# Will this change to a Trainium2 kernel pass its check?

The kernel runs 3 model parts in a row (bertb, ebf, cerebras) on the 8 cores of one Trainium2 chip. It is written with Tile and Bass and kept as a source tree under src/, which a build step joins into one file. The check builds it, runs it in the instruction-level simulator with the race detector on, and compares the outputs with a reference. The source before the change passes.

## The change

~~~diff
--- a/src/bertb/attend_order.py
+++ b/src/bertb/attend_order.py
@@ -45,9 +45,7 @@
         for i in range(N_KEY):
             attend.exponential(k, c, i)
             if i == 0 and c:
-                log = attend.log_sum(k, y, c - 1)
-            if i == 1 and c:
-                attend.mix(k, y, c - 1, attend.inverse(k, y, c - 1, log), read)
+                attend.mix(k, y, c - 1, attend.inverse(k, y, c - 1, attend.log_sum(k, y, c - 1)), read)
             for item in ahead(c, i):
                 if item == (attend.score, 2, 0, 0):
                     y.wait(nc.tensor, queries)
--- a/src/bertb/ffn.py
+++ b/src/bertb/ffn.py
@@ -1,6 +1,6 @@
 from src.bertb import norms
 from src.bertb.config import LOC, WIDE
-from src.bertb.plan import ATT, B_DOWN, B_O, FLOW, PE_END, PE_VEC
+from src.bertb.plan import AFTER, ATT, B_DOWN, B_O, FLOW, PE_END, PE_VEC
 from src.common import hidden, stream, vec
 from src.common.mm import accumulate, cols, pair
 from src.common.types import ACT
@@ -16,10 +16,11 @@
     return [k.arena.bank(bank, 64, 384, row0=64 * b) for b in range(2)]
 def pads(k, y):
     y.wait(k.nc.gpsimd, (k.s.pe, PE_VEC), y.at("pool"))
-    for name in ("recv", "x1T", "hidT"):
+    for name in ("recv", "x1T"):
         y.up("pool", k.nc.gpsimd.memset(k.t[name][:, :, LOC:], 0.0))
-def zero_rows(k, y):
-    return y.up("pool", k.nc.gpsimd.memset(k.t["rows1"][:], 0.0))
+def late_pads(k, y):
+    y.wait(k.nc.gpsimd, (k.s.pe, AFTER["turn", 1, 0]))
+    return [y.up("pool", k.nc.gpsimd.memset(ap, 0.0)) for ap in (k.t["hidT"][:, :, LOC:], k.t["rows1"][:])]
 class Flow:
     def __init__(self, k, y, pads):
         self.k, self.y, self.pads, self.free, self.there, self.bias = k, y, pads, {}, {}, cols(k.t["vec"], column("bertb_b_up"), 24)
@@ -41,8 +42,8 @@
         k.nc.tensor.wait_ge(k.s.first["rows0"], 32)
         rows, m = ((64, 64), (120, 128))[i]
         for b, ps in enumerate(halves(k, i, PROJECT[i])):
-            part = slice(384 * b, 384 * b + 384)
-            accumulate(k.nc, ps, [(t["ident"][0:rows, 0:m], t["own"][0:rows, i, part])], stop=False)
+            accumulate(k.nc, ps, [(t["ident"][0:rows, 0:m], t["own"][0:rows, i, 384 * b : 384 * b + 384])], stop=False)
+        for b, ps in enumerate(halves(k, i, PROJECT[i])):
             accumulate(k.nc, ps, [(t["ones"][:, 0:m], t["rows0"][:, B_O + 384 * b : B_O + 384 * b + 384])], start=False, stop=False)
     def project(self, i):
         k, y, t = self.k, self.y, self.k.t
@@ -63,8 +64,7 @@
         self.there["normed", i] = (norms.norm_a0, norms.norm_a1)[i](k, y)
     def turn(self, i):
         k, y = self.k, self.y
-        there = (norms.turn0, norms.turn1)[i](k, y, self.there["normed", i])
-        self.there["x1T", i] = there if i == 0 else (there,)
+        self.there["x1T", i] = (norms.turn0, norms.turn1)[i](k, y, self.there["normed", i])
         self.free[2] = self.there["x1T", i][0]
         if i:
             self.free |= dict.fromkeys((3, 4, 5), (k.s.att["ex"], ATT["ex"]))
@@ -88,11 +88,13 @@
         m = (64, 128)[i]
         if i:
             k.nc.tensor.wait_ge(k.s.att["mv"], ATT["mv"])
+            self.y.wait(k.nc.tensor, self.late_pads)
         else:
             self.y.wait(k.nc.tensor, self.free[DOWN[0]])
         for b, ps in enumerate(halves(k, i, DOWN[i])):
             accumulate(k.nc, ps, [(t["ones"][:, 0:m], t["rows0"][:, B_DOWN + 384 * b : B_DOWN + 384 * b + 384])], stop=False)
-            for c in range(3):
+        for c in range(3):
+            for b, ps in enumerate(halves(k, i, DOWN[i])):
                 accumulate(k.nc, ps[:, 128 * c : 128 * c + 128], [(t["x1T"][:, 3 * b + c, COLS[i]], t["ident"][:])], start=False, stop=False)
     def down(self, i, h):
         k, y, t = self.k, self.y, self.k.t
@@ -107,8 +109,8 @@
             op = accumulate(k.nc, ps, [(t["hidT"][:, h, COLS[i]], part)], start=False, stop=h == 23)
         if h == 23 or (i == 0 and h % 6 == 5):
             self.there["out", i] = y.up("pe", op)
-    def run(self):
-        k, y = self.k, self.y
+    def run(self, late_pads):
+        k, y, self.late_pads = self.k, self.y, late_pads
         for step, i, h in FLOW[3:]:
             if step in ("project", "turn"):
                 getattr(self, step)(i)
--- a/src/bertb/norms.py
+++ b/src/bertb/norms.py
@@ -27,14 +27,19 @@
 def turn1(k, y, normed):
     nc, t = k.nc, k.t
     gain, bias = cols(t["vec"], column("bertb_g_a"), 6), cols(t["vec"], column("bertb_b_a"), 6)
-    src = lambda c: k.arena.bank16(2, 128, 120, 120 * c)
+    src = lambda c: k.arena.bank16(2 - c // 3, 128, 120, 120 * (c % 3))
     y.wait(nc.tensor, normed)
     for c in range(6):
         op = nc.tensor.transpose(src(c), t["zhat1"][:, 128 * c : 128 * c + 128], t["ident"][0:120, 0:120])
-    y.wait(nc.vector, y.up("pe", op))
+        if c % 3 == 2:
+            y.wait(nc.vector if c == 2 else nc.scalar, y.up("pe", op))
     for c in range(6):
-        y.up("dve", nc.vector.tensor_scalar(t["x1T"][:, c, 64:184], src(c), gain[c], bias[c], ALU.mult, ALU.add))
-    return y.at("dve")
+        out = t["x1T"][:, c, 64:184]
+        if c < 3:
+            y.up("dve", nc.vector.tensor_scalar(out, src(c), gain[c], bias[c], ALU.mult, ALU.add))
+        else:
+            y.up("act", nc.scalar.activation(out=out, in_=src(c), func=ACT.Identity, bias=bias[c], scale=gain[c]))
+    return y.at("dve"), y.at("act")
 def norm_a0(k, y):
     x0 = k.arena.bank(1, 128, 384)
     y.wait(k.nc.vector, y.at("pe"))
--- a/src/bertb/plan.py
+++ b/src/bertb/plan.py
@@ -32,13 +32,13 @@
         ("rinv", [64, 512], F32, 9632),
     ]
     ffn = [
-        ("zhat0", [128, 384], BF16, 15392),
-        ("zhat1", [120, D], BF16, 16896),
-        ("x1T", [128, 6, WIDE], BF16, 18432),
-        ("hidT", [128, 24, WIDE], BF16, 20736),
-        ("tmp0", [128, 384], F32, 15392),
-        ("gm_bm0", [128, 2, 384], BF16, 33024),
-        ("tmp1", [120, D], F32, 29952),
+        ("gm_bm0", [128, 2, 384], BF16, 33856),
+        ("x1T", [128, 6, WIDE], BF16, 35648),
+        ("zhat1", [120, D], BF16, 37952),
+        ("zhat0", [128, 384], BF16, 39488),
+        ("hidT", [128, 24, WIDE], BF16, 40256),
+        ("tmp1", [120, D], F32, 49472),
+        ("tmp0", [128, 384], F32, 62752),
     ]
     return A.table(arena, A.WORK, A.END, first + over_xs + ffn)
 PROJECT_AT, TURN_AT, UP_AT = 5, 14, 16
@@ -56,7 +56,7 @@
 def raises(step, tile, h):
     if step == "down":
         return int(h == 23 if tile else h % 6 == 5)
-    return {"vec": 3, "project": 1, "turn": 2 - tile, "up": 1}[step]
+    return {"vec": 3, "project": 1, "turn": 2, "up": 1}[step]
 PE_PROJECT, PE_ATTEND, PE_VEC = 1, 18, 21
 FLOW, AFTER = flow(), {}
 PE_END = PE_VEC
--- a/src/common/stream.py
+++ b/src/common/stream.py
@@ -8,6 +8,7 @@
     halves: list
     done: int
     third: tuple = ()
+    own: tuple = ()
 def by_chunks(source, k):
     rows = slice(None)
     return [((rows, slice(0, k)), source[:, 0:k]), ((rows, slice(k, None)), source[:, k:])]
@@ -19,11 +20,12 @@
     after: int
     third: tuple
 def place(arena, units):
-    out = {}
+    out, ring = {}, []
     for u, unit in enumerate(units):
         assert len(unit.halves) == 2, unit.name
-        t = arena.place(unit.name, unit.shape, BF16, BASE + u % N_SLOT * SLOT)
-        out[unit.name] = Placed(unit.name, t, u, unit.halves, units[u - N_SLOT].done if u >= N_SLOT else 0, unit.third)
+        offset, after = unit.own or (BASE + len(ring) % N_SLOT * SLOT, ring[-N_SLOT].done if len(ring) >= N_SLOT else 0)
+        ring += [] if unit.own else [unit]
+        out[unit.name] = Placed(unit.name, arena.place(unit.name, unit.shape, BF16, offset), u, unit.halves, after, unit.third)
     return out
 def load(nc, s, units):
     for p in units:
--- a/src/ebf/gate.py
+++ b/src/ebf/gate.py
@@ -18,7 +18,7 @@
         if h % 6 == 0:
             stream.arrived(nc.tensor, s, w)
         if i < 4:
-            nc.tensor.wait_ge(s.dve, n.dve - 6)
+            nc.tensor.wait_ge(s.dve, n.dve - 7)
             nc.tensor.wait_ge(s.act, n.act)
         ps, free = k.arena.bank(i % 4, 128, LOC), (s.act, n.act + i - 3) if i >= 4 else None
         weights = lambda c: w.tensor[:, c, 128 * (h % 6) : 128 * (h % 6) + 128]
--- a/src/ebf/norm_in.py
+++ b/src/ebf/norm_in.py
@@ -1,5 +1,5 @@
 from src.common import norm, transpose
-from src.common.mm import cols, halves, warm
+from src.common.mm import cols, halves
 from src.common.vec import column
 from src.ebf.config import EPS, LOC
 def emit(k, n):
@@ -8,7 +8,6 @@
     nc.vector.wait_ge(s.dve, n.dve)
     norm.stats(nc, s, n.dve, halves(x), t["stat"], LOC, 16, EPS, t["par"])
     norm.apply(nc, s, n.dve + 4, n.pool + 1, t["xhat"][:], x, t["stat"], LOC, 16)
-    warm(k, 5, 8)
     nc.tensor.wait_ge(s.dve, n.dve + 5)
     transpose.to_psum(nc, s, k.arena, t["xhat"], t["ident"], LOC, (0, 1))
     nc.vector.wait_ge(s.pe, n.pe + 1)
--- a/src/ebf/plan.py
+++ b/src/ebf/plan.py
@@ -68,11 +68,14 @@
         window = lambda q: bass.AP(pbpad, pid * -32 + (736 - 256 * (2 - q) + 6 * b * PB), [[1, 40], [PB, 6], [1, D]])
         parts = [(slice(40 * q, 40 * q + 40), window(q)) for q in range(3)]
         return Unit(f"ebf_bias{b}", [LOC, 6, D], parts[0:2], PE_ATTEND + 2 + 4 * b, parts[2])
-    part = lambda b, done: Unit(f"ebf_in{b}", [128, 6, D], by_chunks(w("in", D * b, D * b + D), 3), PE_GATE + done)
+    part = lambda b, done, *own: Unit(f"ebf_in{b}", [128, 6, D], by_chunks(w("in", D * b, D * b + D), 3), PE_GATE + done, (), *own)
+    values, attended = before.PE_VEC, before.AFTER["turn", 1, 0]
     out = [
         Unit("ebf_k", [128, 6, D], by_chunks(w("k", 0, D), 3), PE_KEYS + 7),
-        Unit("ebf_v", [128, 6, D], by_chunks(w("v", 0, D), 3), PE_GATE),
-        part(2, 6), part(3, 12), bias(0), part(0, 19), part(1, 26),
+        part(2, 6, (A.WORK + 15392, values)),
+        part(3, 12, (A.WORK + 24608, values)),
+        Unit("ebf_v", [128, 6, D], by_chunks(w("v", 0, D), 3), PE_GATE, (), (A.WORK + 4608, attended)),
+        bias(0), part(0, 19), part(1, 26),
         Unit("ebf_q", [128, 6, D], by_chunks(w("q", 0, D), 3), PE_SCALE),
         bias(1),
     ]
--- a/src/ebf/taps.py
+++ b/src/ebf/taps.py
@@ -1,6 +1,7 @@
 from src.common.types import ALU
 from src.common.vec import column
 from src.ebf.config import LOC, OWN, own
+from src.ebf.plan import PE_GATE
 def query_bias(k, y):
     b_q = k.t["vec"][:, column("ebf_b_q") : column("ebf_b_q") + 6]
     y.wait(k.nc.vector, y.at("dve"))
@@ -20,6 +21,7 @@
     return n._replace(pool=n.pool + 5)
 def prob_rows(k, n):
     k.nc.gpsimd.wait_ge(k.s.pool, n.pool)
+    k.nc.gpsimd.wait_ge(k.s.pe, PE_GATE + 12)
     k.nc.gpsimd.memset(k.t["prob"][96:128], 0.0).then_inc(k.s.pool, 1)
     k.nc.gpsimd.wait_ge(k.s.pool, n.pool + 1)
     return n._replace(pool=n.pool + 1)
--- a/src/schedule.py
+++ b/src/schedule.py
@@ -66,11 +66,14 @@
     attend_order.emit(k, y, queries, read, flow.beside())
     tables.load(k, tables.GELU)
     mix.send_b(k)
-    exchange.grant(k, "kv_free", pe=bertb_plan.AFTER["turn", 1, 0])
+    hid_pads, rows1 = ffn.late_pads(k, y)
     load.late_sync(k)
-    ebf_load.rows(k, ffn.zero_rows(k, y)[1])
-    stream.load(nc, s, [u for u in k.u.values() if 0 < u.after <= ebf_plan.PE_PROJECT])
-    flow.run()
+    units = [u for u in k.u.values() if 0 < u.after <= ebf_plan.PE_PROJECT]
+    stream.load(nc, s, units[:2])
+    ebf_load.rows(k, rows1[1])
+    nc.sync.wait_ge(s.tx, 48)
+    stream.load(nc, s, units[2:])
+    flow.run(hid_pads)
     n = norms.norm_m1(k, y.n, bertb_plan.AFTER["down", 1, 23])
     return taps.select(k, n)
 def early_loads(k, pid):
@@ -90,12 +93,14 @@
     k.nc.sync.wait_ge(k.s.rx["mix0a"], 16)
     step(10, 11)
 def ebf(k, n, pid):
+    written = n.dve
     n = norm_in.emit(k, n)
+    exchange.grant(k, "kv_free", pe=bertb_plan.PE_END, dve=written)
     n = ebf_project.keys_values(k, n)
     ebf_project.send(k, n)
-    n = taps.prob_rows(k, n)
     n = norms.norm_m0(k, n, bertb_plan.PE_END)
     exchange.grant(k, "hand_free", dve=n.dve)
+    n = taps.prob_rows(k, n)
     n = gate.up(k, n)
     n = ebf_project.queries(k, n)
     queries = n
~~~

## Review

The change moves the bertb feed-forward tiles, gives three ebf weight tiles their own offsets and moves the kv_free grant. What does src/schedule.py order around these steps, on which engines and in which sequence?

~~~text
$ cat -n src/schedule.py | sed -n '1,80p'
1	from contextlib import ExitStack
2	from src.bertb import attend_order, ffn, load, mix, norms, output, project
3	from src.bertb import plan as bertb_plan
4	from src.cerebras import attend as cer_attend
5	from src.cerebras import fold
6	from src.cerebras import load as cer_load
7	from src.cerebras import mlp as cer_mlp
8	from src.cerebras import out as cer_out
9	from src.cerebras import output as cer_output
10	from src.cerebras import plan as cer_plan
11	from src.cerebras import project as cer_project
12	from src.common import arena as A
13	from src.common import consts, exchange, sems, stream, tables, vec
14	from src.common.kernel import Kernel
15	from src.common.tally import Tally
16	from src.common.types import BF16, Counts
17	from src.ebf import attend as ebf_attend
18	from src.ebf import gate, hand, merge, mlp, norm_in, taps
19	from src.ebf import load as ebf_load
20	from src.ebf import output as ebf_output
21	from src.ebf import plan as ebf_plan
22	from src.ebf import project as ebf_project
23	def run(tc, ins, outs):
24	    nc = tc.nc
25	    with ExitStack() as stack:
26	        arena = A.Arena(nc, stack)
27	        t = consts.tensors(arena) | bertb_plan.tensors(arena) | ebf_plan.tensors(arena)
28	        early, late = t | cer_plan.early(arena), cer_plan.tensors(arena)
29	        t = early | late
30	        shapes = {"y0": [1280, 768], "y1": [768, 768], "y1_all": [256, 768], "xpad": [264, 768], "pbpad": [12, ebf_plan.PB]}
31	        dram = {name: nc.dram_tensor(f"{name}_rows", shape, BF16) for name, shape in shapes.items()}
32	        k = Kernel(nc, sems.alloc(tc), t, {}, arena, ins, dram, {})
33	        d0, d1 = k.s.done
34	        first = [x[:] for x in early.values()] + [arena.psum[:]] + [dram[x][:] for x in ("y1", "y1_all", "xpad", "pbpad")]
35	        with tc.tile_critical(name="bertb_ebf", done={(d0, 1): [dram["y0"][:]], (d0, 2): first}):
36	            first_loads(k)
37	            pid = consts.index(k)
38	            k.u.update(stream.place(arena, bertb_plan.units(ins) + ebf_plan.units(ins, dram["pbpad"], pid) + cer_plan.units(ins, pid)))
39	            first += [u.tensor[:] for u in k.u.values()]
40	            n = bertb(k, pid)
41	            n = ebf(k, n, pid)
42	        store(nc, tc, pid, [(outs[0][:, :], dram["y0"][:, :])])
43	        last = [x[:] for name, x in late.items() if name != "y2_all0"] + [t[name][:] for name in cer_plan.FROM_BEFORE]
44	        last += [u.tensor[:] for u in k.u.values() if u.name.startswith("cerebras")] + [arena.psum[:], dram["y1_all"][:]]
45	        with tc.tile_critical(name="cerebras", done={(d1, 1): [dram["y1"][:]], (d1, 2): [t["y2_all0"][:]], (d1, 3): last}):
46	            cerebras(k, n, pid)
47	        pairs = [(outs[2][128 * i : 128 * i + 128, :], t[f"y2_all{i}"][:]) for i in range(2)]
48	        store(nc, tc, pid, [(outs[1][:, :], dram["y1"][:, :])] + pairs)
49	def first_loads(k):
50	    consts.load_id(k.nc, k.s, k.t)
51	    load.first(k)
52	def bertb(k, pid):
53	    nc, s, t = k.nc, k.s, k.t
54	    n = consts.emit(nc, s, Counts(), k.arena, t)
55	    k.regs["half"] = consts.parity(k, n)
56	    early_loads(k, pid)
57	    n = project.frames(k, n)
58	    n = project.emit(k, n)
59	    n = project.half_of_b(k, n)
60	    y = Tally(k, n)
61	    queries = y.at("pool")
62	    ffn.pads(k, y)
63	    flow = ffn.Flow(k, y, y.at("pool"))
64	    read = mix.send_segs(k, y)
65	    mix.send_a(k, y)
66	    attend_order.emit(k, y, queries, read, flow.beside())
67	    tables.load(k, tables.GELU)
68	    mix.send_b(k)
69	    exchange.grant(k, "kv_free", pe=bertb_plan.AFTER["turn", 1, 0])
70	    load.late_sync(k)
71	    ebf_load.rows(k, ffn.zero_rows(k, y)[1])
72	    stream.load(nc, s, [u for u in k.u.values() if 0 < u.after <= ebf_plan.PE_PROJECT])
73	    flow.run()
74	    n = norms.norm_m1(k, y.n, bertb_plan.AFTER["down", 1, 23])
75	    return taps.select(k, n)
76	def early_loads(k, pid):
77	    early = [u for u in k.u.values() if not u.after]
78	    step = lambda lo, hi: stream.load(k.nc, k.s, early[lo:hi])
79	    step(0, 4)
80	    load.rows_sync(k)
~~~

schedule.py showed kv_free granted at line 69 after the turn of tile 1, and weight loads in one call at line 72. Which offsets do bertb tiles have, and what lies in the freed ranges of WORK?

~~~text
$ cat -n src/bertb/plan.py | sed -n '1,80p'
1	from concourse import bass
2	from src.bertb.config import D, HALF, LOC, T, WIDE
3	from src.common import arena as A
4	from src.common.stream import Unit, by_chunks
5	from src.common.types import BF16, F32
6	PAD = T + 8
7	def tensors(arena):
8	    first = [
9	        ("xs", [128, 10, D], BF16, 0),
10	        ("xT", [128, 6, PAD], BF16, 15360),
11	        ("wkqv", [128, 3, 6, 192], BF16, 30816),
12	        ("ka", [128, T], BF16, 42336),
13	        ("kb", [128, T], BF16, 44896),
14	        ("qa", [128, T], BF16, 47456),
15	        ("qbn", [64, PAD], BF16, 50016),
16	        ("qb", [128, 8 * HALF], BF16, 52608),
17	        ("vab", [128, 10, 2, 128], BF16, 54080),
18	        ("recv", [128, 8, WIDE], BF16, 59200),
19	        ("rows0", [128, 2112], BF16, 62272),
20	        ("own", [120, 2, D], BF16, 67136),
21	        ("gm_bm", [120, 2, D], BF16, 70208),
22	        ("pm", [128, 12], F32, 73280),
23	        ("nm", [128, 16], BF16, 73344),
24	        ("bkq", [128, 3], F32, 73376),
25	        ("y0a", [128, 384], BF16, 73568),
26	        ("y0b", [120, D], BF16, 75104),
27	    ]
28	    over_xs = [
29	        ("pt", [128, 4, 512], BF16, 0),
30	        ("mixa", [64, PAD], BF16, 4096),
31	        ("send", [128, 8, LOC], BF16, 6688),
32	        ("rinv", [64, 512], F32, 9632),
33	    ]
34	    ffn = [
35	        ("zhat0", [128, 384], BF16, 15392),
36	        ("zhat1", [120, D], BF16, 16896),
37	        ("x1T", [128, 6, WIDE], BF16, 18432),
38	        ("hidT", [128, 24, WIDE], BF16, 20736),
39	        ("tmp0", [128, 384], F32, 15392),
40	        ("gm_bm0", [128, 2, 384], BF16, 33024),
41	        ("tmp1", [120, D], F32, 29952),
42	    ]
43	    return A.table(arena, A.WORK, A.END, first + over_xs + ffn)
44	PROJECT_AT, TURN_AT, UP_AT = 5, 14, 16
45	BESIDE = 12
46	def flow():
47	    out = [("vec", 1, 0), ("project", 1, 0), ("turn", 1, 0)] + [("up", 1, h) for h in range(24)]
48	    up0 = [("up", 0, h) for h in range(24)]
49	    for h in range(24):
50	        out += [("project", 0, 0)] * (h == PROJECT_AT) + [("turn", 0, 0)] * (h == TURN_AT) + [("down", 1, h)]
51	        if h >= UP_AT:
52	            out += up0[(h - UP_AT) * BESIDE // (24 - UP_AT) : (h - UP_AT + 1) * BESIDE // (24 - UP_AT)]
53	    for h in range(24):
54	        out += up0[BESIDE + h : BESIDE + h + 1] + [("down", 0, h)]
55	    return out
56	def raises(step, tile, h):
57	    if step == "down":
58	        return int(h == 23 if tile else h % 6 == 5)
59	    return {"vec": 3, "project": 1, "turn": 2 - tile, "up": 1}[step]
60	PE_PROJECT, PE_ATTEND, PE_VEC = 1, 18, 21
61	FLOW, AFTER = flow(), {}
62	PE_END = PE_VEC
63	for item in FLOW:
64	    PE_END += raises(*item)
65	    AFTER[item] = PE_END
66	ATT = {"sc": 48, "mx": 48, "nm": 16, "rw": 16, "rc": 5, "st": 50, "ex": 50, "av": 50, "mv": 5}
67	B_KQV, B_O, B_DOWN = 0, 576, 1344
68	def units(ins):
69	    wo, up, down = ins["bertb_w_o"], ins["bertb_w_up"], ins["bertb_w_down"]
70	    lo, hi = slice(0, 64), slice(64, 128)
71	    out = []
72	    for h in range(2):
73	        a = bass.AP(wo, 128 * h * D, [[D, 64], [192 * D, 4], [1, D]])
74	        b = bass.AP(wo, 64 * D, [[D, 64], [192 * D, 4], [1, D]])
75	        out.append(Unit(f"bertb_wo{h}", [128, 4, D], [(lo, a), (hi, b)], AFTER["project", 0, 0]))
76	    for b in range(4):
77	        src = up[:, 768 * b : 768 * b + 768].rearrange("(k p) n -> p k n", p=128)
78	        out.append(Unit(f"bertb_up{b}", [128, 6, 768], by_chunks(src, 3), AFTER["up", 0, 6 * b + 5]))
79	    for b in range(4):
80	        src = down[768 * b : 768 * b + 768, :].rearrange("(k p) n -> p k n", p=128)
~~~

Alongside the bertb plan, where do the ebf tiles lie, what are the PE counts, and in which order do the ebf units stand?

~~~text
$ cat -n src/ebf/plan.py | sed -n '1,80p'
1	from concourse import bass
2	from src.bertb import plan as before
3	from src.common import arena as A
4	from src.common.stream import Unit, by_chunks
5	from src.common.types import BF16, F32
6	from src.ebf.config import D, LOC, MID, OWN
7	PE_NORM = before.PE_END
8	PE_KEYS = PE_NORM + 2
9	PE_GATE = PE_KEYS + 8
10	PE_QUERIES = PE_GATE + 26
11	PE_SCALE = PE_QUERIES + 6
12	PE_ATTEND = PE_SCALE + 1
13	PE_PROJECT = PE_ATTEND + 6
14	PE_MERGE = PE_PROJECT + 9
15	PE_NORM_M = PE_MERGE + 4
16	PE_UP = PE_NORM_M + 3
17	PE_DOWN = PE_UP + 12
18	PE_HAND = PE_DOWN + 1
19	PE_END = PE_HAND + 2
20	B_V, B_MERGE, B_DOWN = 0, 768, 1536
21	PB = 1552
22	def tensors(arena):
23	    diagonals = A.table(arena, A.DIAG, A.WORK, [("dg7", [128, 12, 7, 128], BF16, 0), ("dg3", [128, 12, 3, 128], BF16, 21504)])
24	    return diagonals | A.table(
25	        arena, A.WORK, A.END,
26	        [
27	            ("rows1", [128, 2304], BF16, 0),
28	            ("mixn", [128, D], BF16, 4608),
29	            ("mixT1", [128, 6, LOC], BF16, 6144),
30	            ("aT", [128, 12, LOC], BF16, 9632),
31	            ("uT", [128, 12, LOC], BF16, 12512),
32	            ("cT", [128, 12, LOC], BF16, 15392),
33	            ("sq", [128, 12, LOC], BF16, 18272),
34	            ("mean_g", [128, LOC], F32, 21152),
35	            ("var_g", [LOC, 2], F32, 21632),
36	            ("diag_g", [LOC, LOC], F32, 27840),
37	            ("gated", [128, 12, MID], BF16, 22112),
38	            ("pairT", [128, 12, MID], BF16, 24576),
39	            ("mT", [128, 12, 128], BF16, 15392),
40	            ("ones_f", [128, 128], F32, 74592),
41	            ("prob", [128, 2, D], BF16, 29344),
42	            ("probT", [128, 2, 6, 128], BF16, 32416),
43	            ("key_all", [128, 8, 6, OWN], BF16, 35648),
44	            ("value_all", [128, 6, D], BF16, 44864),
45	            ("xhat", [LOC, D], BF16, 54080),
46	            ("haT", [128, 6, LOC], BF16, 55616),
47	            ("hgT", [128, 6, LOC], BF16, 57056),
48	            ("key_own", [128, 6, OWN], BF16, 58496),
49	            ("value_own", [OWN, D], BF16, 59648),
50	            ("qT", [128, 6, 128], BF16, 61184),
51	            ("x2", [OWN, D], BF16, 65792),
52	            ("xhat2", [OWN, D], BF16, 67328),
53	            ("h2T", [128, 6, OWN], BF16, 68864),
54	            ("hid1T", [128, 12, 128], BF16, 18464),
55	            ("y1", [OWN, D], BF16, 61184),
56	            ("hand_all", [128, 8, 6, 32], BF16, 62720),
57	            ("max_sum", [LOC, 24], F32, 28320),
58	            ("sel", [LOC, 128], BF16, 74336),
59	            ("ha_own", [128, 6, 128], BF16, 68672),
60	            ("xhat3", [32, D], BF16, 54080),
61	            ("hand_own", [128, 6, 32], BF16, 58496),
62	        ],
63	    )
64	def units(ins, pbpad, pid):
65	    w = lambda name, c0, c1: ins[f"ebf_w_{name}"][:, c0:c1].rearrange("(k p) n -> p k n", p=128)
66	    rows = lambda name, r0, r1: ins[f"ebf_w_{name}"][r0:r1, :].rearrange("(k p) n -> p k n", p=128)
67	    def bias(b):
68	        window = lambda q: bass.AP(pbpad, pid * -32 + (736 - 256 * (2 - q) + 6 * b * PB), [[1, 40], [PB, 6], [1, D]])
69	        parts = [(slice(40 * q, 40 * q + 40), window(q)) for q in range(3)]
70	        return Unit(f"ebf_bias{b}", [LOC, 6, D], parts[0:2], PE_ATTEND + 2 + 4 * b, parts[2])
71	    part = lambda b, done: Unit(f"ebf_in{b}", [128, 6, D], by_chunks(w("in", D * b, D * b + D), 3), PE_GATE + done)
72	    out = [
73	        Unit("ebf_k", [128, 6, D], by_chunks(w("k", 0, D), 3), PE_KEYS + 7),
74	        Unit("ebf_v", [128, 6, D], by_chunks(w("v", 0, D), 3), PE_GATE),
75	        part(2, 6), part(3, 12), bias(0), part(0, 19), part(1, 26),
76	        Unit("ebf_q", [128, 6, D], by_chunks(w("q", 0, D), 3), PE_SCALE),
77	        bias(1),
78	    ]
79	    for b in range(2):
80	        out.append(Unit(f"ebf_out{b}", [128, 6, D], by_chunks(rows("out", D * b, D * b + D), 3), PE_PROJECT + 3))
~~~

The plans give tmp0 as 62752 to 64288 inside rows0 (62272 to 66496), ebf_v as 4608 to 13824, in2 as 15392 to 24608 and in3 as 24608 to 33824. Where does the feed-forward flow read rows0 and own, and which waits stand before those matmuls?

~~~text
$ cat -n src/bertb/ffn.py | sed -n '1,80p'
1	from src.bertb import norms
2	from src.bertb.config import LOC, WIDE
3	from src.bertb.plan import ATT, B_DOWN, B_O, FLOW, PE_END, PE_VEC
4	from src.common import hidden, stream, vec
5	from src.common.mm import accumulate, cols, pair
6	from src.common.types import ACT
7	from src.common.vec import column
8	from src.ebf import taps
9	COLS = (slice(0, 64), slice(64, WIDE))
10	TOKENS = (slice(0, 64), slice(64, LOC))
11	PROJECT, UP, DOWN = (1, 0), ((3, 5, 0, 2), (3, 4, 5, 0)), (4, 6)
12	EARLY = 6
13	def halves(k, i, bank):
14	    if i:
15	        return [pair(k.arena, bank, 128)[:, b] for b in range(2)]
16	    return [k.arena.bank(bank, 64, 384, row0=64 * b) for b in range(2)]
17	def pads(k, y):
18	    y.wait(k.nc.gpsimd, (k.s.pe, PE_VEC), y.at("pool"))
19	    for name in ("recv", "x1T", "hidT"):
20	        y.up("pool", k.nc.gpsimd.memset(k.t[name][:, :, LOC:], 0.0))
21	def zero_rows(k, y):
22	    return y.up("pool", k.nc.gpsimd.memset(k.t["rows1"][:], 0.0))
23	class Flow:
24	    def __init__(self, k, y, pads):
25	        self.k, self.y, self.pads, self.free, self.there, self.bias = k, y, pads, {}, {}, cols(k.t["vec"], column("bertb_b_up"), 24)
26	    def beside(self):
27	        k, y = self.k, self.y
28	        out = {35: [self.vec], 37: [lambda: self.residual(1)], 44: [lambda: self.project(1)], 49: [lambda: self.turn(1)]}
29	        for c in range(EARLY):
30	            out.setdefault(36 + c, []).append(lambda c=c: taps.gate(k, y, c, c + 1))
31	        return out
32	    def vec(self):
33	        k, y = self.k, self.y
34	        k.nc.tensor.wait_ge(k.s.att["mx"], ATT["mx"])
35	        y.n = vec.transpose(k.nc, k.s, y.n, k.arena, k.t["vec_rows"], k.t["ident"], k.t["vec"], 2)
36	        self.free[2] = y.at("dve")
37	        taps.query_bias(k, y)
38	    def residual(self, i):
39	        k, t = self.k, self.k.t
40	        k.nc.tensor.wait_ge(k.s.first["own"], 64)
41	        k.nc.tensor.wait_ge(k.s.first["rows0"], 32)
42	        rows, m = ((64, 64), (120, 128))[i]
43	        for b, ps in enumerate(halves(k, i, PROJECT[i])):
44	            part = slice(384 * b, 384 * b + 384)
45	            accumulate(k.nc, ps, [(t["ident"][0:rows, 0:m], t["own"][0:rows, i, part])], stop=False)
46	            accumulate(k.nc, ps, [(t["ones"][:, 0:m], t["rows0"][:, B_O + 384 * b : B_O + 384 * b + 384])], start=False, stop=False)
47	    def project(self, i):
48	        k, y, t = self.k, self.y, self.k.t
49	        wo = [k.u[f"bertb_wo{h}"] for h in range(2)]
50	        if i:
51	            for w in wo:
52	                stream.arrived(k.nc.tensor, k.s, w)
53	            y.wait(k.nc.tensor, self.pads)
54	        else:
55	            self.residual(0)
56	        for sem in (("mix0b", "mix0c"), ("mix0a",))[i]:
57	            k.nc.tensor.wait_ge(k.s.rx[sem], 16)
58	        for r in range(8):
59	            for b, ps in enumerate(halves(k, i, PROJECT[i])):
60	                w = wo[r % 2].tensor[:, r // 2, 384 * b : 384 * b + 384]
61	                op = accumulate(k.nc, ps, [(t["recv"][:, r, COLS[i]], w)], start=False, stop=r == 7)
62	        y.up("pe", op)
63	        self.there["normed", i] = (norms.norm_a0, norms.norm_a1)[i](k, y)
64	    def turn(self, i):
65	        k, y = self.k, self.y
66	        there = (norms.turn0, norms.turn1)[i](k, y, self.there["normed", i])
67	        self.there["x1T", i] = there if i == 0 else (there,)
68	        self.free[2] = self.there["x1T", i][0]
69	        if i:
70	            self.free |= dict.fromkeys((3, 4, 5), (k.s.att["ex"], ATT["ex"]))
71	            self.free[0] = self.there["normed", 1]
72	    def up(self, i, h):
73	        k, y, t = self.k, self.y, self.k.t
74	        w = k.u[f"bertb_up{h // 6}"]
75	        if h == 0:
76	            y.wait(k.nc.tensor, *self.there["x1T", i])
77	        if i and h % 6 == 0:
78	            stream.arrived(k.nc.tensor, k.s, w)
79	        bank = UP[i][h % 4]
80	        ps = k.arena.bank(bank, 128, (64, 120)[i])
~~~

How does the stream place units in ring slots, and what does it wait for before each load?

~~~text
$ cat -n src/common/stream.py | sed -n '1,70p'
1	from typing import NamedTuple
2	from src.common.arena import BASE, N_SLOT, SLOT
3	from src.common.sems import N_LOAD
4	from src.common.types import BF16
5	class Unit(NamedTuple):
6	    name: str
7	    shape: list
8	    halves: list
9	    done: int
10	    third: tuple = ()
11	def by_chunks(source, k):
12	    rows = slice(None)
13	    return [((rows, slice(0, k)), source[:, 0:k]), ((rows, slice(k, None)), source[:, k:])]
14	class Placed(NamedTuple):
15	    name: str
16	    tensor: object
17	    number: int
18	    halves: list
19	    after: int
20	    third: tuple
21	def place(arena, units):
22	    out = {}
23	    for u, unit in enumerate(units):
24	        assert len(unit.halves) == 2, unit.name
25	        t = arena.place(unit.name, unit.shape, BF16, BASE + u % N_SLOT * SLOT)
26	        out[unit.name] = Placed(unit.name, t, u, unit.halves, units[u - N_SLOT].done if u >= N_SLOT else 0, unit.third)
27	    return out
28	def load(nc, s, units):
29	    for p in units:
30	        if p.after:
31	            nc.sync.wait_ge(s.pe, p.after)
32	        if p.number >= N_LOAD:
33	            nc.sync.wait_ge(s.load[p.number % N_LOAD], 32 * (p.number // N_LOAD))
34	        for index, source in p.halves:
35	            nc.sync.dma_start(out=p.tensor[index], in_=source).then_inc(s.load[p.number % N_LOAD], 16)
36	        if p.third:
37	            nc.sync.dma_start(out=p.tensor[p.third[0]], in_=p.third[1]).then_inc(s.first[p.name], 16)
38	def arrived(engine, s, p):
39	    engine.wait_ge(s.load[p.number % N_LOAD], 32 * (p.number // N_LOAD + 1))
40	    if p.third:
41	        engine.wait_ge(s.first[p.name], 16)
~~~

Which reads and writes does gate.up make on the gate weights, aT, uT, cT and sq, and with which counts?

~~~text
$ cat -n src/ebf/gate.py | sed -n '1,80p'
1	from src.common import hidden, stream
2	from src.common.mm import accumulate, cols
3	from src.common.types import ACT, ALU
4	from src.common.vec import column
5	from src.ebf.config import CH, EPS, LOC
6	ORDER = tuple(range(12, 24)) + tuple(range(12))
7	SUM_AT, VAR_AT = 13, 20
8	def up(k, n):
9	    nc, s, t = k.nc, k.s, k.t
10	    bias = cols(t["vec"], column("ebf_b_in"), 24)
11	    for i, h in enumerate(ORDER):
12	        if i == SUM_AT:
13	            sum_channels(k, n)
14	            center(k, n)
15	        if i == VAR_AT:
16	            variance(k, n)
17	        w = k.u[f"ebf_in{h // 6}"]
18	        if h % 6 == 0:
19	            stream.arrived(nc.tensor, s, w)
20	        if i < 4:
21	            nc.tensor.wait_ge(s.dve, n.dve - 6)
22	            nc.tensor.wait_ge(s.act, n.act)
23	        ps, free = k.arena.bank(i % 4, 128, LOC), (s.act, n.act + i - 3) if i >= 4 else None
24	        weights = lambda c: w.tensor[:, c, 128 * (h % 6) : 128 * (h % 6) + 128]
25	        dst = t["uT"][:, h - 12, :] if h >= 12 else t["aT"][:, h, :]
26	        pairs, pe = [(weights(c), t["hgT"][:, c, :]) for c in range(6)], n.pe + i + 1 + (i >= SUM_AT) + (i >= VAR_AT)
27	        hidden.chunk(k, ps, pairs, free, pe, dst, ACT.Gelu_apprx_tanh, bias[h])
28	    return n._replace(pe=n.pe + 26, act=n.act + 24, dve=n.dve + 5, pool=n.pool + 1)
29	def sum_channels(k, n):
30	    k.nc.tensor.wait_ge(k.s.act, n.act + 12)
31	    k.nc.tensor.wait_ge(k.s.dve, n.dve)
32	    ones = k.t["ones"][:, 0:128]
33	    accumulate(k.nc, k.arena.bank(4, 128, LOC), [(ones, k.t["uT"][:, c, :]) for c in range(12)]).then_inc(k.s.pe, 1)
34	def everywhere(stat):
35	    return stat.unsqueeze(1).broadcast_to([128, 12, LOC])
36	def center(k, n):
37	    nc, s, t = k.nc, k.s, k.t
38	    nc.vector.wait_ge(s.pe, n.pe + SUM_AT + 1)
39	    nc.vector.tensor_scalar(t["mean_g"][:], k.arena.bank(4, 128, LOC), 1.0 / CH, None, ALU.mult).then_inc(s.dve, 1)
40	    nc.vector.wait_ge(s.dve, n.dve + 1)
41	    nc.vector.tensor_tensor(t["cT"][:], t["uT"][:], everywhere(t["mean_g"][:]), ALU.subtract).then_inc(s.dve, 1)
42	    nc.vector.wait_ge(s.dve, n.dve + 2)
43	    nc.vector.tensor_tensor(t["sq"][:], t["cT"][:], t["cT"][:], ALU.mult).then_inc(s.dve, 1)
44	def variance(k, n):
45	    nc, s, t = k.nc, k.s, k.t
46	    nc.tensor.wait_ge(s.dve, n.dve + 3)
47	    var = k.arena.bank(5, LOC, 1)
48	    accumulate(nc, var, [(t["sq"][:, c, :], t["ones"][:, 0:1]) for c in range(12)]).then_inc(s.pe, 1)
49	    nc.vector.wait_ge(s.pe, n.pe + VAR_AT + 2)
50	    nc.vector.tensor_scalar(t["var_g"][:, 0:1], var, 1.0 / CH, EPS, ALU.mult, ALU.add).then_inc(s.dve, 1)
51	    nc.gpsimd.wait_ge(s.dve, n.dve + 4)
52	    nc.gpsimd.tensor_tensor(t["var_g"][:, 1:2], t["var_g"][:, 0:1], t["par"][0:LOC, 4:5], ALU.pow).then_inc(s.pool, 1)
53	    nc.vector.wait_ge(s.pool, n.pool + 1)
54	    nc.vector.tensor_scalar(t["diag_g"][:], t["ident"][0:LOC, 0:LOC], t["var_g"][:, 1:2], None, ALU.mult).then_inc(s.dve, 1)
55	def scale(k, n):
56	    nc, s, t = k.nc, k.s, k.t
57	    nc.tensor.wait_ge(s.dve, n.dve)
58	    rstd = k.arena.bank(4, 128, LOC)
59	    accumulate(nc, rstd, [(t["ones_f"][0:LOC, :], t["diag_g"][:])]).then_inc(s.pe, 1)
60	    nc.vector.wait_ge(s.pe, n.pe + 1)
61	    nc.vector.tensor_tensor(t["cT"][:], t["cT"][:], everywhere(rstd), ALU.mult).then_inc(s.dve, 1)
62	    return n._replace(pe=n.pe + 1, dve=n.dve + 1)
63	def gains(k, n):
64	    nc, s, t = k.nc, k.s, k.t
65	    gain, bias = cols(t["vec"], column("ebf_g_s"), 12), cols(t["vec"], column("ebf_b_s"), 12)
66	    nc.vector.wait_ge(s.dve, n.dve)
67	    nc.scalar.wait_ge(s.dve, n.dve)
68	    for c in range(7):
69	        nc.vector.tensor_scalar(t["uT"][:, c, :], t["cT"][:, c, :], gain[c], bias[c], ALU.mult, ALU.add).then_inc(s.dve, 1)
70	    for c in range(7, 12):
71	        nc.scalar.activation(out=t["uT"][:, c, :], in_=t["cT"][:, c, :], func=ACT.Identity, bias=bias[c], scale=gain[c]).then_inc(s.act, 1)
72	    nc.vector.wait_ge(s.dve, n.dve + 7)
73	    nc.vector.wait_ge(s.act, n.act + 5)
74	    for side, edge in ((2, slice(0, 4)), (3, slice(LOC - 4, LOC))):
75	        nc.vector.tensor_scalar(t["uT"][:, :, edge], t["uT"][:, :, edge], t["par"][:, side : side + 1], None, ALU.mult).then_inc(s.dve, 1)
76	    return n._replace(dve=n.dve + 9, act=n.act + 5)
~~~

Open so far: hidT pads (40256 to 49472) over ka, kb and qa; ebf_v over send, mixa and rinv; x1T over wkqv; in2 and in3 over xT; DVE count in gate; queue order. Turn 1 sits in slot 49: what does attention emit after it?

~~~text
$ cat -n src/bertb/attend_order.py | sed -n '1,80p'
1	from src.bertb import attend, project
2	from src.bertb.attend import CHUNKS, N_KEY
3	from src.bertb.config import SEG0, T
4	PIECES = [(c, u, piece) for c in range(len(CHUNKS)) for u in range(len(attend.units(c))) for piece in range(3)]
5	EARLY = 18
6	VALUES = [(c, i) for c in range(3) for i in range(project.CHUNKS[c][1] // 128)]
7	def step(j):
8	    if j < 29:
9	        return (j - EARLY) * 10 // 11
10	    if j < 37:
11	        return 10 + (j - 29) * 10 // 8
12	    return j - 17 if j < 42 else 26 + (j - 42) * 3 // 2
13	def ahead(c, i):
14	    out = [(attend.score, *PIECES[j]) for j in range(EARLY, len(PIECES)) if step(j) == N_KEY * c + i]
15	    if i in (5, 6) and c + 1 < len(CHUNKS):
16	        u = len(attend.units(c + 1))
17	        out += [(attend.turn, c + 1, j) for j in range(u) if (j == u - 1) == (i == 6)]
18	    return out
19	def run(k, item):
20	    item[0](k, *item[1:])
21	    if item[0] is attend.score and item[3] == 2:
22	        attend.negate(k, *item[1:3])
23	def emit(k, y, queries, read, beside):
24	    nc, s, n = k.nc, k.s, y.n
25	    nc.tensor.wait_ge(s.act, n.act)
26	    nc.tensor.wait_ge(s.dve, n.dve)
27	    nc.tensor.wait_ge(s.pool, 12)
28	    nc.scalar.wait_ge(s.pe, n.pe)
29	    nc.vector.wait_ge(s.pe, n.pe)
30	    for edge in (slice(SEG0 - 4, SEG0), slice(T, T + 8)):
31	        nc.vector.memset(k.t["mixa"][:, edge], 0.0)
32	    for j, piece in enumerate(PIECES[:EARLY]):
33	        run(k, (attend.score, *piece))
34	        if j % 2:
35	            project.values(k, n, *VALUES[j // 2])
36	    project.values(k, n, *VALUES[-1])
37	    y.add(pe=3, act=3)
38	    for u in range(4):
39	        attend.turn(k, 0, u)
40	    attend.row_copy(k, 0)
41	    y.wait(nc.tensor, y.at("act"))
42	    for e in range(3):
43	        attend.turned(k, e)
44	    for c in range(len(CHUNKS)):
45	        for i in range(N_KEY):
46	            attend.exponential(k, c, i)
47	            if i == 0 and c:
48	                log = attend.log_sum(k, y, c - 1)
49	            if i == 1 and c:
50	                attend.mix(k, y, c - 1, attend.inverse(k, y, c - 1, log), read)
51	            for item in ahead(c, i):
52	                if item == (attend.score, 2, 0, 0):
53	                    y.wait(nc.tensor, queries)
54	                run(k, item)
55	            if i == 6 and c + 1 < len(CHUNKS):
56	                attend.row_copy(k, c + 1)
57	            attend.product(k, c, i)
58	            if N_KEY * c + i + 3 < N_KEY * len(CHUNKS):
59	                attend.turned(k, N_KEY * c + i + 3)
60	            for step in beside.get(N_KEY * c + i, ()):
61	                step()
62	    attend.mix(k, y, c, attend.inverse(k, y, c, attend.log_sum(k, y, c)), read)
~~~

For the same hazards, which tiles do score, exponential, log_sum and inverse read and write, and on which engine?

~~~text
$ cat -n src/bertb/attend.py | sed -n '1,80p'
1	from concourse import bass
2	from src.bertb.config import T
3	from src.common import softmax
4	from src.common.mm import accumulate
5	from src.common.types import ACT, ALU, AX
6	CHUNKS = (("a", 512, 512), ("a", 1024, 256), ("b", 256, 480), ("a", 0, 512), ("b", 0, 256))
7	KEYS = ((0, 512), (512, 512), (1024, 256))
8	N_KEY = T // 128
9	N_UNIT = sum(-(-q // 128) for _, _, q in CHUNKS)
10	RING = 4
11	def units(c):
12	    _, q0, nq = CHUNKS[c]
13	    return [(q0 + u, min(128, nq - u)) for u in range(0, nq, 128)]
14	def unit0(c):
15	    return sum(len(units(i)) for i in range(c))
16	def mix_bank(c):
17	    return 7 - c % 2
18	def score(k, c, u, piece):
19	    nc, att = k.nc, k.s.att
20	    head, (q, m) = CHUNKS[c][0], units(c)[u]
21	    key, n = KEYS[piece]
22	    j = 3 * (unit0(c) + u) + piece
23	    ps = k.arena.bank(j % 3, m, n)
24	    pair = (k.t[f"q{head}"][:, q : q + m], k.t[f"k{head}"][:, key : key + n])
25	    accumulate(nc, ps, [pair], after=(att["mx"], j - 2) if j >= 3 else None).then_inc(att["sc"], 1)
26	    nc.vector.wait_ge(att["sc"], j + 1)
27	    nc.vector.tensor_reduce(k.t["pm"][0:m, j % 12 : j % 12 + 1], ps, AX.X, ALU.max).then_inc(att["mx"], 1)
28	def negate(k, c, u):
29	    nc, att = k.nc, k.s.att
30	    m, g = units(c)[u][1], unit0(c) + u
31	    nc.vector.wait_ge(att["mx"], 3 * g + 3)
32	    if g >= 8:
33	        nc.vector.wait_ge(att["rw"], g - 7)
34	    softmax.neg_max(nc, k.t["nm"][0:m, g % 8 : g % 8 + 1], k.t["pm"][0:m, 3 * g % 12 : 3 * g % 12 + 3], att["nm"])
35	def turn(k, c, u):
36	    nc, att = k.nc, k.s.att
37	    m, g = units(c)[u][1], unit0(c) + u
38	    nc.tensor.wait_ge(att["nm"], g + 1)
39	    if u == 0 and c >= 2:
40	        nc.tensor.wait_ge(att["mv"], c - 1)
41	    row = k.arena.bank(mix_bank(c), 1, m, 128 * u, row0=64)
42	    nc.tensor.matmul(row, k.t["nm"][0:m, g % 8 : g % 8 + 1], k.t["ident"][0:m, 0:m], start=True, stop=True).then_inc(att["rw"], 1)
43	def row_copy(k, c):
44	    head, q0, nq = CHUNKS[c]
45	    k.nc.scalar.wait_ge(k.s.att["rw"], unit0(c + 1))
46	    k.nc.scalar.copy(k.t[f"q{head}"][64:65, q0 : q0 + nq], k.arena.bank(mix_bank(c), 1, nq, row0=64)).then_inc(k.s.att["rc"], 1)
47	def turned(k, e):
48	    nc, att = k.nc, k.s.att
49	    c, i = e // N_KEY, e % N_KEY
50	    head, q0, nq = CHUNKS[c]
51	    if i == 0:
52	        nc.tensor.wait_ge(att["rc"], c + 1)
53	    keys, queries = k.t[f"k{head}"][:, 128 * i : 128 * i + 128], k.t[f"q{head}"][:, q0 : q0 + nq]
54	    accumulate(nc, k.arena.bank(3 + e % 3, 128, nq), [(keys, queries)], after=(att["ex"], e - 2) if e >= 3 else None).then_inc(att["st"], 1)
55	def exponential(k, c, i):
56	    nc, att = k.nc, k.s.att
57	    nq, e = CHUNKS[c][2], N_KEY * c + i
58	    nc.scalar.wait_ge(att["st"], e + 1)
59	    if e >= RING:
60	        nc.scalar.wait_ge(att["av"], e - RING + 1)
61	    nc.scalar.activation(out=k.t["pt"][:, e % RING, 0:nq], in_=k.arena.bank(3 + e % 3, 128, nq), func=ACT.Exp).then_inc(att["ex"], 1)
62	def product(k, c, i):
63	    nc, att = k.nc, k.s.att
64	    head, _, nq = CHUNKS[c]
65	    e = N_KEY * c + i
66	    values, exps = k.t["vab"][:, i, "ab".index(head), :], k.t["pt"][:, e % RING, 0:nq]
67	    accumulate(
68	        nc, k.arena.bank(mix_bank(c), 128, nq), [(values, exps)], start=i == 0, stop=i == N_KEY - 1, after=(att["ex"], e + 1)
69	    ).then_inc(att["av"], 1)
70	def log_sum(k, y, c):
71	    nc, att, t = k.nc, k.s.att, k.t
72	    nq = CHUNKS[c][2]
73	    nc.scalar.wait_ge(att["av"], N_KEY * (c + 1))
74	    if c:
75	        nc.scalar.wait_ge(att["mv"], c)
76	    return y.up("act", nc.scalar.activation(out=t["rinv"][:, 0:nq], in_=k.arena.bank(mix_bank(c), 64, nq, row0=64), func=ACT.Ln))
77	def inverse(k, y, c, log):
78	    rinv = k.t["rinv"][:, 0 : CHUNKS[c][2]]
79	    y.wait(k.nc.scalar, log)
80	    return y.up("act", k.nc.scalar.activation(out=rinv, in_=rinv, func=ACT.Exp, scale=-1.0))
~~~

The new sync wait is tx 48: which sends raise tx, and which tiles do they read?

~~~text
$ cat -n src/bertb/mix.py | sed -n '1,80p'
1	from src.bertb.config import LOC, SEG0
2	from src.bertb.project import windows
3	from src.common import exchange
4	def send_segs(k, y):
5	    nc, s, t = k.nc, k.s, k.t
6	    nc.gpsimd.wait_ge(s.att["mv"], 2)
7	    y.wait(nc.gpsimd, y.at("pool"))
8	    segs = windows(t["mixa"], SEG0 - 4, 40).rearrange("p (g r) q -> p g r q", g=3)
9	    read = y.up("pool", nc.gpsimd.tensor_copy(t["send"][0:64, :, 64:].rearrange("p r (g q) -> p g r q", g=3), segs))
10	    nc.gpsimd.wait_ge(s.att["mv"], 3)
11	    y.wait(nc.gpsimd, read)
12	    scatter(k, slice(0, 128), slice(64, LOC), "mix0a")
13	    return read
14	def send_a(k, y):
15	    nc, s, t = k.nc, k.s, k.t
16	    nc.gpsimd.wait_ge(s.att["mv"], 4)
17	    y.wait(nc.gpsimd, y.up("pool", nc.gpsimd.tensor_copy(t["send"][0:64, :, 0:64], t["mixa"][:, 0:SEG0].rearrange("p (r q) -> p r q", r=8))))
18	    scatter(k, slice(0, 64), slice(0, 64), "mix0b")
19	def send_b(k):
20	    k.nc.gpsimd.wait_ge(k.s.att["mv"], 5)
21	    scatter(k, slice(64, 128), slice(0, 64), "mix0c")
22	def scatter(k, rows, cols, sem):
23	    exchange.scatter(k, k.t["recv"][rows, :, cols], k.t["send"][rows, :, cols], sem, "R p S f -> S p R f")
~~~

All PE attention work precedes turn 1 in slot 49, and the pool waits for mv 5 before the late pads. For the prefetch order: what does ebf_load.rows load, on which queue, and which waits does it put there?

~~~text
$ cat -n src/ebf/load.py | sed -n '1,60p'
1	from concourse import bass
2	from src.ebf.plan import B_DOWN, B_MERGE, B_V, PB
3	def position_bias(k):
4	    nc, s, pad, pb = k.nc, k.s, k.dram["pbpad"], k.ins["ebf_pos_bias"]
5	    for lo, hi, src in ((4, 1539, 0), (0, 4, 0), (1539, PB, 0)):
6	        nc.sync.dma_start(out=pad[:, lo:hi], in_=pb[:, src : src + hi - lo]).then_inc(s.first["pbpad"], 16)
7	    nc.sync.wait_ge(s.first["pbpad"], 48)
8	def rows(k, pool):
9	    nc, s = k.nc, k.s
10	    nc.sync.wait_ge(s.pool, pool)
11	    for col, name in ((B_V, "ebf_b_v"), (B_MERGE, "ebf_b_merge"), (B_DOWN, "ebf_b_mdown")):
12	        nc.sync.dma_start(out=k.t["rows1"][0:1, col : col + 768], in_=bass.AP(k.ins[name], 0, [[768, 1], [1, 768]])).then_inc(s.first["row1"], 16)
~~~

For the DVE count n.dve - 7 in gate.up: how many DVE increments does norm_m0 make, and which tiles does scale touch?

~~~text
$ cat -n src/bertb/norms.py | sed -n '77,125p'
77	def norm_m0(k, n, pe):
78	    nc, s, t = k.nc, k.s, k.t
79	    ps = k.arena.bank(4, 128, 384)
80	    nc.vector.wait_ge(s.first["bcast0"], 64)
81	    nc.vector.wait_ge(s.pe, pe)
82	    stats0(k, n, ps, False)
83	    nc.vector.wait_ge(s.dve, n.dve + 5)
84	    scale(k, n._replace(dve=n.dve + 5, pool=n.pool + 1), t["tmp0"][:], ps, t["gm_bm0"][:, 0, :], t["stat"][:, 0:16])
85	    rstd = t["stat"][:, norm.RSTD : norm.RSTD + 1]
86	    nc.vector.scalar_tensor_tensor(t["y0a"][:], t["tmp0"][:], rstd, t["gm_bm0"][:, 1, :], ALU.mult, ALU.add).then_inc(s.dve, 1)
87	    return n._replace(dve=n.dve + 7, pool=n.pool + 1)
88	def scale(k, n, tmp, ps, gain, stat):
89	    nc, s = k.nc, k.s
90	    nc.vector.scalar_tensor_tensor(tmp, ps, stat[:, norm.MEAN : norm.MEAN + 1], gain, ALU.subtract, ALU.mult).then_inc(s.dve, 1)
91	    nc.vector.wait_ge(s.dve, n.dve + 1)
92	    nc.vector.wait_ge(s.pool, n.pool)
~~~

For xT and wkqv after PE count 21: what do chunk, values, half_of_b and windows read, and on which engines?

~~~text
$ cat -n src/bertb/project.py | sed -n '80,150p'
80	def chunk(k, y, tiles, c, j, weights=None):
81	    nc, t = k.nc, k.t
82	    lo, size = CHUNKS[c]
83	    g = 2 * c + j
84	    y.wait(nc.tensor, *[tiles[i] for i in range(lo // 128, (lo + size) // 128)], *([weights] if weights else []))
85	    if g >= 4:
86	        y.wait(nc.tensor, *tiles["out"][g - 4])
87	    ps = k.arena.bank(4 + g % 4, 128, size)
88	    there = y.up("pe", accumulate(nc, ps, [(t["wkqv"][:, j, i, 0:128], t["xT"][:, i, lo : lo + size]) for i in range(6)]))
89	    y.wait(nc.vector, there)
90	    y.wait(nc.scalar, there)
91	    bias, a, b = t["bkq"], (t["ka"], t["qa"])[j][0:64, lo : lo + size], (t["kb"], t["qbn"])[j][0:64, lo : lo + size]
92	    second = (0.125, ALU.mult) if j else (None, ALU.bypass)
93	    out = [y.up("dve", nc.vector.tensor_scalar(a, ps[0:64], bias[0:64, j : j + 1], second[0], ALU.add, second[1]))]
94	    scale = 0.125 if j else 1.0
95	    out.append(y.up("act", nc.scalar.activation(out=b, in_=ps[64:128], func=ACT.Identity, bias=bias[64:128, 2 * j : 2 * j + 1], scale=scale)))
96	    tiles.setdefault("out", []).append(out)
97	def values(k, n, c, i):
98	    nc, s, t = k.nc, k.s, k.t
99	    lo, size = CHUNKS[c]
100	    tiles = size // 128
101	    free = (s.act, n.act + 1) if c == 2 and i == 0 else None
102	    ps, first = k.arena.bank(4 + c % 2, 128, 128, 128 * i), lo + 128 * i
103	    accumulate(nc, ps, [(t["xT"][:, j, first : first + 128], t["wkqv"][:, 2, j, 0:128]) for j in range(6)], stop=False, after=free)
104	    op = accumulate(nc, ps, [(t["ones"][:, 0:128], t["rows0"][:, B_KQV + 384 : B_KQV + 512])], start=False)
105	    if i == tiles - 1:
106	        op.then_inc(s.pe, 1)
107	        nc.scalar.wait_ge(s.pe, n.pe + c + 1)
108	        v = k.arena.bank(4 + c % 2, 128, size).rearrange("p (i h c) -> p i h c", i=tiles, h=2)
109	        nc.scalar.copy(t["vab"][:, 4 * c : 4 * c + tiles, :, 0:HEAD], v).then_inc(s.act, 1)
110	def half_of_b(k, n):
111	    nc, s, par = k.nc, k.s, k.t["par"]
112	    nc.gpsimd.wait_ge(s.pool, n.pool)
113	    nc.gpsimd.memset(k.t["qbn"][:, T:], 0.0).then_inc(s.pool, 1)
114	    nc.gpsimd.wait_ge(s.act, n.act)
115	    nc.gpsimd.wait_ge(s.pe, PE_ATTEND)
116	    nc.gpsimd.wait_ge(s.pool, n.pool + 1)
117	    tokens = k.t["qbn"][:, 0:SEG0].rearrange("p (r q) -> p r q", r=8)
118	    halves = k.t["qb"][0:64, :], k.t["send"][0:64].rearrange("p r q -> p (r q)")[:, 0 : 8 * HALF]
119	    for half, out in enumerate(halves):
120	        keep = par[0:64, 1 - half : 2 - half]
121	        first = out[:, 0:256].rearrange("p (r q) -> p r q", r=8)
122	        nc.gpsimd.tensor_scalar(first, tokens[:, :, 32 * half : 32 * half + 32], keep, None, ALU.mult).then_inc(s.pool, 1)
123	        segs = out[:, 256:].rearrange("p (w q) -> p w q", w=24)
124	        nc.gpsimd.tensor_scalar(segs, windows(k.t["qbn"], SEG0 - 4 + 20 * half, 20), keep, None, ALU.mult).then_inc(s.pool, 1)
125	    nc.gpsimd.wait_ge(s.pool, n.pool + 5)
126	    nc.gpsimd.tensor_tensor(halves[0], halves[0], halves[1], ALU.add).then_inc(s.pool, 1)
127	    nc.gpsimd.memset(k.t["send"][64:128], 0.0).then_inc(s.pool, 1)
128	    return n._replace(pool=n.pool + 7)
129	def windows(tensor, first, width):
130	    rows, cols = tensor.shape
131	    return bass.AP(tensor, first, [[cols, rows], [32, 24], [1, width]])
~~~

PE count 21 follows values, and no printed line opened a conflict. The detector's treatment of interleaved columns was not read. Does the check of the changed kernel pass?

## Verdict

1. The change moves feed-forward tiles, gives ebf_v, in2 and in3 places in WORK, splits turn1 over DVE and ACT, and grants kv_free later.
2. in2 and in3 (15392 to 33824) cover xT and part of wkqv. Their loads wait for PE 21, after the values matmuls.
3. ebf_v (4608 to 13824) covers mixa, send and rinv. The rows1 count follows mv 5 on the pool, and tx 48 covers three scatters. aT and uT follow PE_GATE in PE order.
4. hidT (40256 to 49472) covers ka, kb and qa. Turn 1 stands in slot 49 after all score, turned and product matmuls; late_pads wait for it, and down 1 waits for the pads.
5. turn1 now also uses bank 1; up(1,0) waits for both engines before residual(0).
6. tmp0 (62752 to 64288) covers B_O in rows0; norm_m0 waits for PE_END. The key and value ranges cover x1T, hidT and tmp1; the grant waits for PE_END and norm_m1's DVE count.
7. prob_rows waits for twelve gate chunks, which need DVE n.dve - 7 (before norm_m0) and ACT, not later pool work. norm_m0's pool work stands ahead.
8. The ring skips own units while numbers stay in load order. Weighing most is step 4: the pads and ACT writes touch interleaved, disjoint columns, likely accepted; the detector's rule remains unread.

Forecast: passes.

## The check

~~~text
tile_stack_bertb_ebf_cerebras.py: 49 modules, 2281 lines
Relative error of output 0 in the simulator: 3.541e-03
Relative error of output 1 in the simulator: 5.658e-03
Relative error of output 2 in the simulator: 6.468e-03
1 passed
~~~

## What the pass rests on

The changed kernel passed, so the race detector accepted the interleaved pad columns and the orders in the verdict. The question now is whether the tx wait on the sync queue alone separates the load of ebf_v from the scatters that read send.

The new tile ebf_v (WORK+4608 to WORK+13824) covers send (6688 to 9632). The scatters of src/bertb/mix.py read send by remote DMA and raise tx by 16 each at their end. The pool waits for mv 5 before it issues mix0c; the rows1 count, raised later on the pool, shows that the scatters were issued, not that they ended. The sync wait for tx 48 in src/schedule.py guards their source until they end. Without it the load of ebf_v may write send during the last scatter, mix0c, with nothing to order the two, and the kernel should fail with a data race.

~~~diff
--- a/src/schedule.py
+++ b/src/schedule.py
@@ -71,7 +71,6 @@
     units = [u for u in k.u.values() if 0 < u.after <= ebf_plan.PE_PROJECT]
     stream.load(nc, s, units[:2])
     ebf_load.rows(k, rows1[1])
-    nc.sync.wait_ge(s.tx, 48)
     stream.load(nc, s, units[2:])
     flow.run(hid_pads)
     n = norms.norm_m1(k, y.n, bertb_plan.AFTER["down", 1, 23])
~~~

Data race: the race detector should report a RaceCondition between the sync DMA write of ebf_v and the remote DMA read of send on a core; the build itself should succeed.

~~~text
tile_stack_bertb_ebf_cerebras.py: 49 modules, 2280 lines
E   concourse.bass_interp.WorkerRaceCondition: Worker process crashed during simulation: 1 (exit code 1), 3 (exit code 1), 4 (exit code 1), 5 (exit code 1), 6 (exit code 1), 7 (exit code 1), 8 (exit code 1)
E   Worker 1 raised bass_rust.RaceCondition: Single-core race (core 0)
E   WRITE(timed_kernel/ebf_v_231) without proper synchronization with prior op READ(timed_kernel/send_124) that updates tx to 16, but this WRITE only waited on tx >= 0. The prior op reads the source of core 0's remote-DMA group 0: 4 of 8 directions arrived; core 0 semaphore 145: arrival value 2, this WRITE is ordered after 16; core 3 semaphore 145: arrival value 4, this WRITE is ordered after 0; core 5 semaphore 145: arrival value 6, this WRITE is ordered after 0; core 2 semaphore 145: arrival value 6, this WRITE is ordered after 0 (semaphore values counted in increments since the start of the program). The current op is SDMA packets on HWDGE queue of SP (qSPDynamicHW) engines 0,1,2,3,4,5,6,7,8,9,10,11,12,13,14,15 (#84 on engine 0).
E   Prior Instruction I-583 :  PL RemoteDMABroadcastHostgenTriggerAnt out=[dt.bfloat16@timed_kernel/recv_113_set+64:[[1536, 128], [192, 8], [1, 120]]] in=[dt.bfloat16@timed_kernel/send_124_set+64:[[1472, 128], [184, 8], [1, 120]]] contiguous_bytes=240 remote_sem=145 remote_sem_name=rx_mix0a local_sem_update=SyncUpdate(sync_type='semaphore', id=167, ant_name='tx', update_mode='sem-add-imm', update_value=16, update_reg=None) src_stride_d=368 src_stride_i=262144 src_stride_j=0 dst_stride_s=384 dst_stride_i=262144 dst_stride_j=0 dim_i=128 dim_j=1 dst_shared=False cce=0 cce_dtype=0 replica_group_size=8 port_peer_only=False  layer=timed_kernel
E   Current Instruction I-1282 :  SP DMACopy wait:S[load5]>=32 out=[dt.bfloat16@timed_kernel/ebf_v_231_set:[[4608, 128], [768, 3], [1, 768]]] in=[dt.bfloat16@ebf_w_v_set:[[768, 128], [98304, 3], [1, 768]]] queue=qSPDynamicHW mode=Copy oob_is_err=True cce_op=AluOpType.bypass single_packet=False ant_dge_precooked=True  update:S[load5]+=16 layer=timed_kernel
E   Prior READ AP: PhysicalAccessPattern(ap=[[1472, 128], [1, 120]], offset=64, dtype=dt.bfloat16, dynamic_ap_info=None, memref='timed_kernel/send_124', memsetref='timed_kernel/send_124_set', shape_register=None, bass_ap=None)
E   Current WRITE AP: PhysicalAccessPattern(ap=[[4608, 128], [768, 3], [1, 768]], offset=0, dtype=dt.bfloat16, dynamic_ap_info=None, memref='timed_kernel/ebf_v_231', memsetref='timed_kernel/ebf_v_231_set', shape_register=None, bass_ap=None)
E   Shadow view of prior READ:518
E   Shadow view of current WRITE:841
E   Prior Instruction Traceback:
E     File "test_sim_stack_bertb_ebf_cerebras.py", line 1161, in test_tile_stack_bertb_ebf_cerebras
E       _rtest()
E     File "test_sim_stack_bertb_ebf_cerebras.py", line 867, in test_tile_stack_bertb_ebf_cerebras
E       _ret = tile_stack_bertb_ebf_cerebras_kernel(tc, ins, outs)
E     File "src/main.py:15, in tile_stack_bertb_ebf_cerebras_kernel
E       schedule__run(tc, ins, outs)
E     File "src/schedule.py:40, in schedule__run
E       n = schedule__bertb(k, pid)
E     File "src/schedule.py:64, in schedule__bertb
E       read = bertb_mix__send_segs(k, y)
E     File "src/bertb/mix.py:12, in bertb_mix__send_segs
E       bertb_mix__scatter(k, slice(0, 128), slice(64, bertb_config__LOC), "mix0a")
E     File "src/bertb/mix.py:23, in bertb_mix__scatter
E       common_exchange__scatter(k, k.t["recv"][rows, :, cols], k.t["send"][rows, :, cols], sem, "R p S f -> S p R f")
E     File "src/common/exchange.py:5, in common_exchange__scatter
E       k.nc.gpsimd.remote_dma_broadcast_einops(out, in_, remote_sem=k.s.rx[sem], local_sem=k.s.tx, rearrange=pattern)
E     File "concourse/bass.py", line 830, in remote_dma_broadcast_einops
E   Current Instruction Traceback:
E     File "test_sim_stack_bertb_ebf_cerebras.py", line 1161, in test_tile_stack_bertb_ebf_cerebras
E       _rtest()
E     File "test_sim_stack_bertb_ebf_cerebras.py", line 867, in test_tile_stack_bertb_ebf_cerebras
E       _ret = tile_stack_bertb_ebf_cerebras_kernel(tc, ins, outs)
E     File "src/main.py:15, in tile_stack_bertb_ebf_cerebras_kernel
E       schedule__run(tc, ins, outs)
E     File "src/schedule.py:40, in schedule__run
E       n = schedule__bertb(k, pid)
E     File "src/schedule.py:74, in schedule__bertb
E       common_stream__load(nc, s, units[2:])
E     File "src/common/stream.py:37, in common_stream__load
E       nc.sync.dma_start(out=p.tensor[index], in_=source).then_inc(s.load[p.number % common_sems__N_LOAD], 16)
E   caused by RuntimeError: in instruction I-1282: OpDebugInfo(OpDebugInfoData { op_name: None, tensorizer_id: None, filename: Some("tile_stack_bertb_ebf_cerebras.py"), lineno: Some(289), bass_funcname: Some("common_stream__load"), kernel_name: Some("test_tile_stack_bertb_ebf_cerebras:timed_kernel"), 
E   (The other workers' errors are in this exception's `raised`, and on stderr.)
1 failed
~~~

## Why

The changed kernel passed. The new place of ebf_v in src/ebf/plan.py, WORK+4608 to WORK+13824, covers send (6688 to 9632), which the three scatters of src/bertb/mix.py read. In src/schedule.py the sync queue waits for tx 48 before it loads ebf_v. With that wait alone removed, worker 1 raised RaceCondition: the load of ebf_v against the read of send by the mix0a scatter, which updates tx to 16, while the load was ordered after tx 0 only. The runs do not isolate the other moved tiles, the interleaved pads, the later kv_free grant or the prob_rows wait.

To carry away: in these runs the load placed over send held with the sync wait for tx 48 before it and raced without that wait.

Read before the verdict: src/schedule.py:1-80, src/bertb/plan.py:1-80, src/ebf/plan.py:1-80, src/bertb/ffn.py:1-80, src/common/stream.py:1-70, src/ebf/gate.py:1-80, src/bertb/attend_order.py:1-80, src/bertb/attend.py:1-80, src/bertb/mix.py:1-80, src/ebf/load.py:1-60, src/bertb/norms.py:77-125, src/bertb/project.py:80-150.
